# Will this change to a Trainium2 kernel pass its check?

The kernel runs 3 model parts in a row (pe, gru, lumina) on the 8 cores of one Trainium2 chip. It is written with Tile and Bass and kept as a source tree under src/, which a build step joins into one file. The check builds it, runs it in the instruction-level simulator with the race detector on, and compares the outputs with a reference. The source before the change passes.

## The change

~~~diff
--- a/src/pe/attention.py
+++ b/src/pe/attention.py
@@ -4,10 +4,12 @@
 PIECES = ((0, 640), (640, 640))
 BANKS_MAX, BANKS_SCORE, BANKS_OUT = (0, 2), (4, 5), (6, 7)
 JOBS = [(j, h) for j in range(len(CHUNKS)) for h in range(2)]
+LEAD = 3
+LATER = (1, 2, 3)
 class State:
     def __init__(self):
         self.max_ring, self.score_ring = softmax.Pass(BANKS_MAX), softmax.Pass(BANKS_SCORE)
-        self.rows, self.weighed, self.logs, self.divided = {}, {}, {}, {}
+        self.rows, self.scored, self.weighed, self.logs, self.inverse, self.divided = {}, {}, {}, {}, {}, {}
 def max_units(k, s, job):
     sb, nc = k.sb, k.nc
     j, h = job
@@ -22,27 +24,22 @@
         mark = k.dve.mark(nc.vector.reduce_max(out=m, in_=sb.pe_m2[:, h, 0:tiles], axis=AXIS.X))
         s.rows[job] = softmax.max_rows(k, m, mark, tiles, s.max_ring, sb.pe_qa[64:65, h, t0 : t0 + n])
     return [lambda t=t, i=i: unit(t, i) for t in range(tiles) for i in range(2)] + [finish]
-def weigh(k, s, job, beside):
-    sb = k.sb
-    j, h = job
+def score(k, s, job, t):
+    sb, (j, h) = k.sb, job
     _, _, t0, n, _, _ = CHUNKS[j]
     probs = (sb.pe_PT0, sb.pe_PT1)[h]
-    out = sb.bank(BANKS_OUT[h])[:, 0:n]
-    scored, beside = {}, list(beside)
-    k.pe.after(k.act, s.rows[job])
-    for t in range(TILES + 2):
-        if t < TILES:
-            free = (k.pe, s.weighed.get((j - 1, h, t)))
-            scored[t] = softmax.score_unit(k, s.score_ring, sb.pe_qa[:, h, t0 : t0 + n], sb.pe_ka[:, h, t * P : (t + 1) * P], n, SCALE, probs[:, t, 0:n], free)
-        if beside:
-            beside.pop(0)()
-        if t >= 2:
-            u = t - 2
-            if u == 0:
-                k.pe.after(k.dve, s.divided.get((j - 1, h)))
-            s.weighed[j, h, u] = softmax.value_unit(k, out, sb.pe_va[:, u, h * P : h * P + P], probs[:, u, 0:n], scored[u], u == 0, u == TILES - 1)
-    for rest in beside:
-        rest()
+    if t == 0:
+        k.pe.after(k.act, s.rows[job])
+    free = (k.pe, s.weighed.get((j - 1, h, t)))
+    s.scored[job, t] = softmax.score_unit(k, s.score_ring, sb.pe_qa[:, h, t0 : t0 + n], sb.pe_ka[:, h, t * P : (t + 1) * P], n, SCALE, probs[:, t, 0:n], free)
+def value(k, s, job, t):
+    sb, (j, h) = k.sb, job
+    n = CHUNKS[j][3]
+    probs = (sb.pe_PT0, sb.pe_PT1)[h]
+    if t == 0:
+        k.pe.after(k.dve, s.divided.get((j - 1, h)))
+        k.pe.after(k.act, s.logs.get((j - 1, h)))
+    s.weighed[j, h, t] = softmax.value_unit(k, sb.bank(BANKS_OUT[h])[:, 0:n], sb.pe_va[:, t, h * P : h * P + P], probs[:, t, 0:n], s.scored[job, t], t == 0, t == TILES - 1)
 def log_sums(k, s, job):
     j, h = job
     n = CHUNKS[j][3]
@@ -50,22 +47,22 @@
     k.act.after(k.pe, s.weighed[j, h, TILES - 1])
     k.act.after(k.dve, s.divided.get((j - 1, 1)))
     s.logs[job] = k.act.mark(softmax.log(k, k.sb.pe_ln[mine, 0:n], k.sb.bank(BANKS_OUT[h])[sums, 0:n]))
+def invert(k, s, j):
+    n = CHUNKS[j][3]
+    for h in range(2):
+        k.act.after(k.act, s.logs[j, h])
+    s.inverse[j] = k.act.mark(softmax.inverse(k, k.sb.pe_rl[:, 0:n], k.sb.pe_ln[:, 0:n]))
 def divide(k, s, j):
     sb, nc = k.sb, k.nc
     _, _, _, n, each, own = CHUNKS[j]
+    k.dve.after(k.act, s.inverse[j])
     for h in range(2):
-        k.act.after(k.act, s.logs[j, h])
-    inverse = k.act.mark(softmax.inverse(k, sb.pe_rl[:, 0:n], sb.pe_ln[:, 0:n]))
-    def scale():
-        k.dve.after(k.act, inverse)
-        for h in range(2):
-            mine = softmax.halves(h == 1)[0]
-            src = sb.bank(BANKS_OUT[h])[mine, 0:n].rearrange("p (c w) -> p c w", w=each)
-            rec = sb.pe_rl[mine, 0:n].rearrange("p (c w) -> p c w", w=each)
-            s.divided[j, h] = k.dve.mark(nc.vector.tensor_mul(sb.pe_mix[mine, :, own : own + each], src, rec))
-        k.pool.after(k.dve, s.divided[j, 1])
-        k.x.scatter(f"mix{j}", sb.pe_mixall[:, :, own : own + each], sb.pe_mix[:, :, own : own + each])
-    return scale
+        mine = softmax.halves(h == 1)[0]
+        src = sb.bank(BANKS_OUT[h])[mine, 0:n].rearrange("p (c w) -> p c w", w=each)
+        rec = sb.pe_rl[mine, 0:n].rearrange("p (c w) -> p c w", w=each)
+        s.divided[j, h] = k.dve.mark(nc.vector.tensor_mul(sb.pe_mix[mine, :, own : own + each], src, rec))
+    k.pool.after(k.dve, s.divided[j, 1])
+    k.x.scatter(f"mix{j}", sb.pe_mixall[:, :, own : own + each], sb.pe_mix[:, :, own : own + each])
 def run(k, p):
     s = State()
     last = len(CHUNKS) - 1
@@ -75,18 +72,25 @@
     k.pe.after(k.dve, p.values[last])
     k.pe.after(k.pool, p.blank)
     tables.use(k, tables.ATTENTION)
-    for unit in max_units(k, s, JOBS[0]):
-        unit()
-    scale = None
-    for i, job in enumerate(JOBS):
-        beside = max_units(k, s, JOBS[i + 1]) if i + 1 < len(JOBS) else []
-        if scale:
-            beside.insert(min(2, len(beside)), scale)
-            scale = None
-        weigh(k, s, job, beside)
-        log_sums(k, s, job)
-        if job[1] == 1:
-            scale = divide(k, s, job[0])
-    scale()
+    maxes = [call for job in JOBS for call in max_units(k, s, job)]
+    units = [(job, t) for job in JOBS for t in range(TILES)]
+    later = {}
+    for _ in range(9 + LEAD):
+        maxes.pop(0)()
+    for i in range(len(units) + 2 + LATER[-1]):
+        if i < len(units):
+            score(k, s, *units[i])
+        if maxes:
+            maxes.pop(0)()
+        if 2 <= i < len(units) + 2:
+            job, t = units[i - 2]
+            value(k, s, job, t)
+            if t == TILES - 1:
+                later.setdefault(i + LATER[0], []).append(lambda job=job: log_sums(k, s, job))
+                if job[1] == 1:
+                    later.setdefault(i + LATER[1], []).append(lambda j=job[0]: invert(k, s, j))
+                    later.setdefault(i + LATER[2], []).append(lambda j=job[0]: divide(k, s, j))
+        for call in later.pop(i, ()):
+            call()
     return s
 
~~~

## Review

The diff reorders score, value, log, inverse and divide calls in src/pe/attention.py. This read of the unchanged file asks how the maximum units and the bank tuples stand before the change, and which marks each step waits for.

~~~text
$ cat -n src/pe/attention.py | sed -n '1,80p'
1	from src.common import softmax, tables
2	from src.common.names import AXIS, P
3	from src.pe.config import CHUNKS, SCALE, TILES
4	PIECES = ((0, 640), (640, 640))
5	BANKS_MAX, BANKS_SCORE, BANKS_OUT = (0, 2), (4, 5), (6, 7)
6	JOBS = [(j, h) for j in range(len(CHUNKS)) for h in range(2)]
7	class State:
8	    def __init__(self):
9	        self.max_ring, self.score_ring = softmax.Pass(BANKS_MAX), softmax.Pass(BANKS_SCORE)
10	        self.rows, self.weighed, self.logs, self.divided = {}, {}, {}, {}
11	def max_units(k, s, job):
12	    sb, nc = k.sb, k.nc
13	    j, h = job
14	    _, _, t0, n, _, _ = CHUNKS[j]
15	    tiles = n // P
16	    def unit(t, i):
17	        k0, width = PIECES[i]
18	        softmax.max_unit(k, s.max_ring, sb.pe_qa[:, h, t0 + t * P : t0 + (t + 1) * P], sb.pe_ka[:, h], k0, width, sb.pe_m2[:, h, t, i : i + 1])
19	    def finish():
20	        m = sb.pe_m1[:, h, 0:tiles]
21	        k.dve.after(*s.max_ring.read[s.max_ring.count - 1])
22	        mark = k.dve.mark(nc.vector.reduce_max(out=m, in_=sb.pe_m2[:, h, 0:tiles], axis=AXIS.X))
23	        s.rows[job] = softmax.max_rows(k, m, mark, tiles, s.max_ring, sb.pe_qa[64:65, h, t0 : t0 + n])
24	    return [lambda t=t, i=i: unit(t, i) for t in range(tiles) for i in range(2)] + [finish]
25	def weigh(k, s, job, beside):
26	    sb = k.sb
27	    j, h = job
28	    _, _, t0, n, _, _ = CHUNKS[j]
29	    probs = (sb.pe_PT0, sb.pe_PT1)[h]
30	    out = sb.bank(BANKS_OUT[h])[:, 0:n]
31	    scored, beside = {}, list(beside)
32	    k.pe.after(k.act, s.rows[job])
33	    for t in range(TILES + 2):
34	        if t < TILES:
35	            free = (k.pe, s.weighed.get((j - 1, h, t)))
36	            scored[t] = softmax.score_unit(k, s.score_ring, sb.pe_qa[:, h, t0 : t0 + n], sb.pe_ka[:, h, t * P : (t + 1) * P], n, SCALE, probs[:, t, 0:n], free)
37	        if beside:
38	            beside.pop(0)()
39	        if t >= 2:
40	            u = t - 2
41	            if u == 0:
42	                k.pe.after(k.dve, s.divided.get((j - 1, h)))
43	            s.weighed[j, h, u] = softmax.value_unit(k, out, sb.pe_va[:, u, h * P : h * P + P], probs[:, u, 0:n], scored[u], u == 0, u == TILES - 1)
44	    for rest in beside:
45	        rest()
46	def log_sums(k, s, job):
47	    j, h = job
48	    n = CHUNKS[j][3]
49	    mine, sums = softmax.halves(h == 1)
50	    k.act.after(k.pe, s.weighed[j, h, TILES - 1])
51	    k.act.after(k.dve, s.divided.get((j - 1, 1)))
52	    s.logs[job] = k.act.mark(softmax.log(k, k.sb.pe_ln[mine, 0:n], k.sb.bank(BANKS_OUT[h])[sums, 0:n]))
53	def divide(k, s, j):
54	    sb, nc = k.sb, k.nc
55	    _, _, _, n, each, own = CHUNKS[j]
56	    for h in range(2):
57	        k.act.after(k.act, s.logs[j, h])
58	    inverse = k.act.mark(softmax.inverse(k, sb.pe_rl[:, 0:n], sb.pe_ln[:, 0:n]))
59	    def scale():
60	        k.dve.after(k.act, inverse)
61	        for h in range(2):
62	            mine = softmax.halves(h == 1)[0]
63	            src = sb.bank(BANKS_OUT[h])[mine, 0:n].rearrange("p (c w) -> p c w", w=each)
64	            rec = sb.pe_rl[mine, 0:n].rearrange("p (c w) -> p c w", w=each)
65	            s.divided[j, h] = k.dve.mark(nc.vector.tensor_mul(sb.pe_mix[mine, :, own : own + each], src, rec))
66	        k.pool.after(k.dve, s.divided[j, 1])
67	        k.x.scatter(f"mix{j}", sb.pe_mixall[:, :, own : own + each], sb.pe_mix[:, :, own : own + each])
68	    return scale
69	def run(k, p):
70	    s = State()
71	    last = len(CHUNKS) - 1
72	    for i in range(len(CHUNKS)):
73	        for which in range(2):
74	            k.pe.after(p.turns[i, which].adder, p.turns[i, which].done)
75	    k.pe.after(k.dve, p.values[last])
76	    k.pe.after(k.pool, p.blank)
77	    tables.use(k, tables.ATTENTION)
78	    for unit in max_units(k, s, JOBS[0]):
79	        unit()
80	    scale = None
~~~

Those lines show pe_m2, pe_m1 and qa row 64 written per half, and that the old log waits on value and divided. The next question is what softmax.max_unit, max_rows, score_unit, value_unit, log and inverse in src/common/softmax.py wait for, and how Pass counts ring slots.

~~~text
$ cat -n src/common/softmax.py | sed -n '1,80p'
1	from src.common.names import ACT, AXIS, P
2	class Pass:
3	    def __init__(self, banks):
4	        self.banks, self.count, self.written, self.read = banks, 0, {}, {}
5	    def take(self, k):
6	        u = self.count
7	        self.count += 1
8	        if u >= len(self.banks):
9	            k.pe.after(*self.read[u - len(self.banks)])
10	        return u, self.banks[u % len(self.banks)]
11	def max_unit(k, ring, q, keys, k0, n, out):
12	    nc = k.nc
13	    u, bank = ring.take(k)
14	    ps = k.sb.bank(bank, 2)
15	    for at in range(0, n, 512):
16	        m = min(512, n - at)
17	        inst = nc.tensor.matmul(ps[:, at : at + m], lhsT=q, rhs=keys[:, k0 + at : k0 + at + m], start=True, stop=True)
18	    ring.written[u] = k.pe.mark(inst)
19	    k.dve.after(k.pe, ring.written[u])
20	    ring.read[u] = (k.dve, k.dve.mark(nc.vector.reduce_max(out=out, in_=ps[:, 0:n], axis=AXIS.X)))
21	def max_rows(k, m, mark, count, ring, q_row):
22	    nc = k.nc
23	    u, bank = ring.take(k)
24	    ps = k.sb.bank(bank)[64:65, 0 : count * P]
25	    k.pe.after(k.dve, mark)
26	    for i in range(count):
27	        inst = nc.tensor.matmul(ps[:, i * P : (i + 1) * P], lhsT=m[:, i : i + 1], rhs=k.sb.k_minus[:, :], start=True, stop=True)
28	    ring.written[u] = k.pe.mark(inst)
29	    k.act.after(k.pe, ring.written[u])
30	    ring.read[u] = (k.act, k.act.mark(nc.scalar.copy(q_row, ps)))
31	    return ring.read[u][1]
32	def score_unit(k, ring, q, keys, n, scale, probs, probs_free):
33	    nc = k.nc
34	    u, bank = ring.take(k)
35	    ps = k.sb.bank(bank)[:, 0:n]
36	    ring.written[u] = k.pe.mark(nc.tensor.matmul(ps, lhsT=keys, rhs=q, start=True, stop=True))
37	    k.act.after(k.pe, ring.written[u])
38	    k.act.after(*probs_free)
39	    ring.read[u] = (k.act, k.act.mark(nc.scalar.activation(out=probs, in_=ps, func=ACT.Exp, scale=scale)))
40	    return ring.read[u][1]
41	def value_unit(k, out, values, probs, probs_mark, first, last):
42	    k.pe.after(k.act, probs_mark)
43	    return k.pe.mark(k.nc.tensor.matmul(out, lhsT=values, rhs=probs, start=first, stop=last))
44	def halves(odd):
45	    return (slice(64, 128), slice(0, 64)) if odd else (slice(0, 64), slice(64, 128))
46	def log(k, out, sums):
47	    return k.nc.scalar.activation(out=out, in_=sums, func=ACT.Ln)
48	def inverse(k, out, logs):
49	    return k.nc.scalar.activation(out=out, in_=logs, func=ACT.Exp, scale=-1.0)
~~~

The read of src/pe/attention.py left the values of CHUNKS, TILES and SCALE unshown, since they come from src/pe/config.py. This grep asks what CHUNKS and TILES hold, so that the unit counts of the maxima and of the scores can be worked out.

~~~text
$ grep -rnE . src/pe/config.py
1:from src.common.names import CORES, P
2:TOKENS, WIDTH, HIDDEN = 1280, 1024, 4096
3:KC = WIDTH // P
4:HEAD = 64
5:TILES = TOKENS // P
6:OWN = TOKENS // CORES
7:SLOTS = 16
8:EPS = 1e-5
9:SCALE = 0.125
10:CHUNKS = ((0, 4, 0, 512, 64, 0), (4, 4, 512, 512, 64, 64), (8, 2, 1024, 256, 32, 128))
11:def columns(ap, chunk):
12:    _, blocks, at, n, _, _ = chunk
13:    return ap[:, at : at + n].rearrange("p (c i b) -> p i c b", c=CORES, i=blocks)
~~~

softmax.py lines 41-43 show value_unit waiting for its probabilities' mark only; config.py lines 5 and 10 give TILES 10 and three CHUNKS. The changed value(j,0,0) runs at i=20j+2, divide(j-1) at 20j+4, so divided.get may yield None. Which file defines after?

~~~text
$ grep -rnE 'def (after|mark|bank|scatter)\b' src
src/common/arena.py:31:    def bank(self, first, count=1):
src/common/lines.py:7:    def mark(self, inst):
src/common/lines.py:15:    def after(self, line, value):
src/common/exchange.py:16:    def scatter(self, key, dst, src, behind=None):
~~~

The grep placed mark and after in src/common/lines.py at lines 7 and 15. This read asks whether after raises, waits or does nothing when divided.get gives None, which decides if value(j,0,0) keeps any wait on divide.

~~~text
$ cat -n src/common/lines.py | sed -n '1,50p'
1	class Line:
2	    def __init__(self, tc, engine, name):
3	        self.e, self.name = engine, name
4	        self.sem = tc.alloc_semaphore(f"line_{name}")
5	        self.n = 0
6	        self.seen = {}
7	    def mark(self, inst):
8	        inst.then_inc(self.sem, 1)
9	        self.n += 1
10	        return self.n
11	    def chain(self, inst):
12	        value = self.mark(inst)
13	        self.after(self, value)
14	        return value
15	    def after(self, line, value):
16	        if value and self.seen.get(line.name, 0) < value:
17	            self.e.wait_ge(line.sem, value)
18	            self.seen[line.name] = value
19	class Batch:
20	    def __init__(self, tc, name):
21	        self.name, self.sem, self.n = name, tc.alloc_semaphore(f"batch_{name}"), 0
22	    def load(self, engine, out, in_):
23	        engine.dma_start(out=out, in_=in_).then_inc(self.sem, 16)
24	        self.n += 16
25	        return self
26	    def done(self, line):
27	        if line.seen.get(self.name, 0) < self.n:
28	            line.e.wait_ge(self.sem, self.n)
29	            line.seen[self.name] = self.n
~~~

lines.py lines 15-18 answer: a None value emits no wait and raises nothing, so value(1,0,0) loses its wait for divide(0). The next question is whether bank(6) maps to fixed PSUM bytes for each chunk, with no rotation that would part the two chunks.

~~~text
$ cat -n src/common/arena.py | sed -n '1,60p'
1	from src.common.names import BF, F32, P
2	FIRST, END = 16512, 229344
3	BANK = 512
4	STAGES = ("start", "qkv", "att", "wo", "up", "down", "gru", "gru_out", "l_in", "l_qkv", "l_att", "l_wo", "l_ff", "l_down", "end")
5	WIDTH = {BF: 2, F32: 4}
6	def row_bytes(shape, dtype):
7	    n = WIDTH[dtype]
8	    for d in shape[1:]:
9	        n *= d
10	    return n
11	def clash(a, b):
12	    (_, at_a, shape_a, type_a, from_a, to_a), (_, at_b, shape_b, type_b, from_b, to_b) = a, b
13	    bytes_meet = at_a < at_b + row_bytes(shape_b, type_b) and at_b < at_a + row_bytes(shape_a, type_a)
14	    stage = STAGES.index
15	    return bytes_meet and stage(from_a) <= stage(to_b) and stage(from_b) <= stage(to_a)
16	class Arena:
17	    def __init__(self, nc, rows):
18	        self.rows = list(rows)
19	        for i, a in enumerate(self.rows):
20	            assert a[1] % 32 == 0 and FIRST + a[1] + row_bytes(a[2], a[3]) <= END, a
21	            for b in self.rows[:i]:
22	                assert not clash(a, b), (a, b)
23	        self._whole = {}
24	        for name, at, shape, dtype, _, _ in self.rows:
25	            self._whole[name] = nc.alloc_sbuf_tensor_at(name, list(shape), dtype, offset=FIRST + at)
26	            setattr(self, name, self._whole[name])
27	        self._psum = nc.alloc_psum_tensor("psum_banks", [P, 8 * BANK], F32)
28	    def whole(self, names):
29	        shapes = {name: shape for name, _, shape, _, _, _ in self.rows}
30	        return [*(self._whole[n][tuple(slice(None) for _ in shapes[n])] for n in names), self._psum[:, :]]
31	    def bank(self, first, count=1):
32	        return self._psum[:, first * BANK : (first + count) * BANK]
33	    def bank_bf(self, first, count=1):
34	        return self.bank(first, count).bitcast(BF)
~~~

arena.py lines 31-32 give bank(6) the same PSUM columns for every chunk, so chunk 1's first value matmuls land on bank 6, which divide(0) still has to read. Where do the library sources or docs say how the race detector treats unordered PSUM accesses from different engines?

~~~text
$ grep -rnE '[Rr]ace.?(detect|condition|check)|data race' lib/concourse
(library or docs, not printed)
~~~

The grep showed line 1412 of bass.py turning race detection on by default. It pointed to line 2 of race_detector.pyi. What does that file say of unordered PSUM accesses from different engines?

~~~text
$ cat -n lib/concourse/race_detector.pyi | sed -n '1,70p'
(library or docs, not printed)
~~~

race_detector.pyi lines 44-49 show that two engines meeting unordered in one PSUM bank and partition quadrant raise a RaceCondition subclass; the fuller list of comparisons was not shown. Besides that hazard, which code outside attention.py uses the State fields, the mix tiles or pe_rl and pe_ln?

~~~text
$ grep -rnE '\.(divided|weighed|logs|inverse|scored|rows)\b|pe_rl|pe_ln|pe_mix|pe_m[12]\b|attention\.|"mix|f"mix' src
src/pe/first.py:21:    norm.rows(k, n, 0)
src/pe/first.py:23:    norm.rows(k, n, 1)
src/pe/first.py:30:            norm.rows(k, n, t)
src/pe/norm.py:7:        self.stats, self.roots, self.rows, self.turned, self.copied = {}, {}, {}, {}, {}
src/pe/norm.py:27:    s.rows[t] = k.dve.mark(
src/pe/norm.py:34:    k.pe.after(k.dve, s.rows[t])
src/pe/output.py:25:        k.dve.after(k.pe, attention.weighed[2, h, 9])
src/pe/output.py:28:        k.x.arrived(k.pe, f"mix{j}")
src/pe/output.py:37:            inst = nc.tensor.matmul(ps, lhsT=sb.w_o[:, r, m * P : (m + 1) * P], rhs=sb.pe_mixall[:, r], start=(r == 0), stop=(r == KC - 1))
src/pe/layer.py:36:        k.stream.push(key, out, in_, [(k.dve, k.norms.rows[TILES - 1])])
src/pe/layer.py:41:    s = attention.run(k, projected)
src/pe/layer.py:48:            k.pe.after(k.dve, s.divided[2, 1])
src/pe/plan.py:23:    ("pe_mixall", A0 + 49664, (P, 8, 160), BF, "start", "wo"),
src/pe/plan.py:29:    ("pe_m2", A0 + 20480, (P, 2, 4, 2), F32, "att", "att"),
src/pe/plan.py:30:    ("pe_m1", A0 + 20608, (P, 2, 4), F32, "att", "att"),
src/pe/plan.py:31:    ("pe_ln", A0 + 20672, (P, 512), F32, "att", "att"),
src/pe/plan.py:32:    ("pe_rl", A0 + 22720, (P, 512), F32, "att", "att"),
src/pe/plan.py:33:    ("pe_mix", A0 + 24768, (P, 8, 160), BF, "att", "wo"),
src/pe/attention.py:10:        self.rows, self.weighed, self.logs, self.divided = {}, {}, {}, {}
src/pe/attention.py:18:        softmax.max_unit(k, s.max_ring, sb.pe_qa[:, h, t0 + t * P : t0 + (t + 1) * P], sb.pe_ka[:, h], k0, width, sb.pe_m2[:, h, t, i : i + 1])
src/pe/attention.py:20:        m = sb.pe_m1[:, h, 0:tiles]
src/pe/attention.py:22:        mark = k.dve.mark(nc.vector.reduce_max(out=m, in_=sb.pe_m2[:, h, 0:tiles], axis=AXIS.X))
src/pe/attention.py:23:        s.rows[job] = softmax.max_rows(k, m, mark, tiles, s.max_ring, sb.pe_qa[64:65, h, t0 : t0 + n])
src/pe/attention.py:32:    k.pe.after(k.act, s.rows[job])
src/pe/attention.py:35:            free = (k.pe, s.weighed.get((j - 1, h, t)))
src/pe/attention.py:42:                k.pe.after(k.dve, s.divided.get((j - 1, h)))
src/pe/attention.py:43:            s.weighed[j, h, u] = softmax.value_unit(k, out, sb.pe_va[:, u, h * P : h * P + P], probs[:, u, 0:n], scored[u], u == 0, u == TILES - 1)
src/pe/attention.py:50:    k.act.after(k.pe, s.weighed[j, h, TILES - 1])
src/pe/attention.py:51:    k.act.after(k.dve, s.divided.get((j - 1, 1)))
src/pe/attention.py:52:    s.logs[job] = k.act.mark(softmax.log(k, k.sb.pe_ln[mine, 0:n], k.sb.bank(BANKS_OUT[h])[sums, 0:n]))
src/pe/attention.py:57:        k.act.after(k.act, s.logs[j, h])
src/pe/attention.py:58:    inverse = k.act.mark(softmax.inverse(k, sb.pe_rl[:, 0:n], sb.pe_ln[:, 0:n]))
src/pe/attention.py:64:            rec = sb.pe_rl[mine, 0:n].rearrange("p (c w) -> p c w", w=each)
src/pe/attention.py:65:            s.divided[j, h] = k.dve.mark(nc.vector.tensor_mul(sb.pe_mix[mine, :, own : own + each], src, rec))
src/pe/attention.py:66:        k.pool.after(k.dve, s.divided[j, 1])
src/pe/attention.py:67:        k.x.scatter(f"mix{j}", sb.pe_mixall[:, :, own : own + each], sb.pe_mix[:, :, own : own + each])
src/gru/layer.py:29:    late = output.rows(k, g, 4, 2, 0, [(k.dve, g.mul_n[5])], sb.g_y1[:, 1])
src/gru/layer.py:30:    return g, late, lambda: output.rows(k, g, 0, 4, 2, [(k.act, g.sig_z[5])], sb.g_y1[:, 0])
src/schedule.py:16:            wide, narrow = mlp.rows(k, y)
src/common/arena.py:18:        self.rows = list(rows)
(46 lines in all)
~~~

The grep named users outside: output.py line 25 takes weighed[2, h, 9], output.py line 28 awaits the mix transfers, layer.py line 48 takes divided[2, 1]. This read asks whether layer.py line 41 and the lines after it use those marks only once run has returned, so that the later divide leaves them set.

~~~text
$ cat -n src/pe/layer.py | sed -n '28,60p'
28	    loads.x[TILES - 1].done(k.sp)
29	    for key, out, in_ in (*load.output_weights(k), *load.up_weights(k), *load.down_weights(k)[:4]):
30	        k.stream.push(key, out, in_)
31	    projected = first.run(k, loads)
32	    for which in range(2):
33	        k.sp.after(projected.turns[2, which].adder, projected.turns[2, which].done)
34	    load.own_rows(k, loads.own)
35	    for key, out, in_ in load.down_weights(k)[4:]:
36	        k.stream.push(key, out, in_, [(k.dve, k.norms.rows[TILES - 1])])
37	    for key, out, in_ in lumina_load.mod_weights(k)[:1]:
38	        k.stream.push(key, out, in_, [(k.pe, projected.last)])
39	    k.cols = vectors.turn(k, loads.late, project.BANK_SPARE)
40	    silu = mod.condition(k, (k.pool, k.cols))
41	    s = attention.run(k, projected)
42	    warm(k, 5, 12)
43	    x_mark = output.own_transposed(k, loads.own, (2, 3), (s.max_ring.read[s.max_ring.count - 1],) * 2)
44	    for key, out, in_ in lumina_load.mod_weights(k)[1:]:
45	        k.stream.push(key, out, in_, [(k.dve, x_mark)])
46	    def idle(i):
47	        if i == 0:
48	            k.pe.after(k.dve, s.divided[2, 1])
49	            k.mod = mod.columns(k, silu, 0, 9)
50	        else:
51	            warm(k, 6, 8)
52	            mod.send(k, k.mod)
53	    h2 = output.run(k, x_mark, s, idle)
54	    tables.use(k, tables.GELU)
55	    act, x2_mark = mlp.up(k, h2)
56	    tables.use(k, tables.GATES)
57	    for line in (k.act, k.dve):
58	        k.x.departed(line, k.x.sent)
59	    gru_layer.prefetch(k)
60	    lumina_layer.prefetch_early(k)
~~~

The state grep showed divide handing its data to k.x.scatter under the mix keys, and an earlier grep placed scatter at src/common/exchange.py line 16. Does scatter depend on the order in which the calls for mix0, mix1 and mix2 are made, or on anything the later divide moves?

~~~text
$ cat -n src/common/exchange.py | sed -n '1,50p'
1	class Exchange:
2	    def __init__(self, tc, nc):
3	        self.tc, self.nc = tc, nc
4	        self.left, self.sent = tc.alloc_semaphore("exchange_left"), 0
5	        self.came = {}
6	    def send(self, key, dst, src, behind=None, **pattern):
7	        if behind:
8	            self.arrived(*behind)
9	        sem = self.tc.alloc_semaphore(f"came_{key}")
10	        self.nc.gpsimd.remote_dma_broadcast_einops(dst, src, sem, self.left, **pattern)
11	        self.sent += self.nc.gpsimd.remote_dma_broadcast_local_sem_inc
12	        self.came[key] = (sem, 16)
13	        return self.sent
14	    def gather(self, key, dst, src, behind=None):
15	        return self.send(key, dst, src, behind, repeat="R p f -> S p R f")
16	    def scatter(self, key, dst, src, behind=None):
17	        return self.send(key, dst, src, behind, rearrange="R p S f -> S p R f")
18	    def arrived(self, line, key):
19	        sem, value = self.came[key]
20	        if line.seen.get(key, 0) < value:
21	            line.e.wait_ge(sem, value)
22	            line.seen[key] = value
23	    def departed(self, line, sent):
24	        if line.seen.get("left", 0) < sent:
25	            line.e.wait_ge(self.left, sent)
26	            line.seen["left"] = sent
~~~

layer.py line 41 completes attention.run before line 48 takes divided[2, 1], and exchange.py lines 6-13 make a semaphore per key and read no divide mark, so neither depends on call order beyond that. What decides is the wait lost between divide(0) and value(1,0,0). What does the check report?

## Verdict

1. The change moves scores, values, logs, inverse and divide into one loop; value trails score by 2, and log, invert and divide trail a job's last value by 1, 2 and 3.
2. Before: softmax.inverse ran right after the odd head's log, and scale sat at index min(2, len) of the next job's beside list. attention.py lines 37-43 ran it at t=2, before value u=0, whose wait at line 42 therefore had a mark.
3. Now: with TILES 10, the last value of job (0,1) is at i=39-20+2=21; log is at 22, invert at 23, divide(0) at 24. value(1,0,0) is at i=20+2=22, and t=1 and t=2 follow at 23 and 24, still ahead of divide(0). divided.get((0,0)) is None, and lines.py 15-18 then emit no wait.
4. value_unit (softmax.py 41-43) waits for the exponential's mark alone. The new logs wait guards the log's read, not divide's. BANKS_OUT[0] is bank 6 for both chunks (arena.py 31-32).
5. So PE overwrites bank 6 while DVE's tensor_mul still needs it; t=2 and t=3 are ordered neither way with it. race_detector.pyi 44-49 raises on this.
6. Closed: score's free mark exists (weighed 20 units earlier, trailing by 2); job 1's maxima finish at i=17-12=5, before its score at 10; log (1,0) at 32 finds divided[0, 1] from 24.
7. Weightiest: step 5, which fires as a data race, likely ahead of wrong values.

Forecast: data race.

## The check

~~~text
tile_stack_pe_gru_lumina.py: 44 modules, 1706 lines
E   concourse.bass_interp.WorkerRaceCondition: Worker process crashed during simulation: 1 (exit code 1), 2 (exit code 1), 3 (exit code 1), 4 (exit code 1), 5 (exit code 1), 6 (exit code 1), 7 (exit code 1), 8 (exit code 1)
E   Worker 1 raised bass_rust.PsumBankConflict: PSUM bank conflict (core 0): DVE READ(psum_banks) and the earlier PE WRITE(psum_banks) both use PSUM bank 6, partitions 0-31, and nothing orders them: the earlier instruction is PE instruction #419 and engine DVE is only synchronized with PE instructions through #414. Two engines may not access one 2048-byte PSUM bank within the same 32-partition quadrant at the same time, reads included and whether or not their bytes overlap (here partitions 0-127 on PE and 0-63 on DVE): the bank is one single-ported RAM per partition and the hardware does not arbitrate. On trn2 the NEFF runs to completion and NRT reports TRAINIUM_NC_ERROR_TYPE_PSUM_COLLISION (NRT_EXEC_COMPLETED_WITH_ERR, code 1004), a colliding read can return corrupted data and a colliding Activation or DVE write is mostly dropped; measured for every pairing of a PE write, an Activation read or write and a DVE read or write in one block, clean across quadrants and across banks. Order the two with a semaphore wait, or put them on different banks. (neuron-cc's scheduler fences such pai
E   Prior Instruction I-1252 :  PE Matmult out=[dt.float32@psum_banks_set+3072:[[4096, 128], [1, 512]]] in=[dt.bfloat16@timed_kernel/pe_PT0_137_set+1536:[[5120, 128], [1, 512]], dt.bfloat16@timed_kernel/pe_va_130_set+768:[[2560, 128], [1, 128]]] start_tensor_calc=False stop_tensor_calc=False tile_size=(128, 128) tile_position=(0, 0)  update:S[line_pe]++1 layer=timed_kernel
E   Current Instruction I-1239 : DVE TensorTensor wait:S[line_act]>=56 out=[dt.bfloat16@timed_kernel/pe_mix_143_set:[[1280, 64], [160, 8], [1, 64]]] in=[dt.float32@psum_banks_set+3072:[[4096, 64], [1, 512]], dt.float32@timed_kernel/pe_rl_142_set:[[512, 64], [1, 512]]] op=AluOpType.mult  update:S[line_dve]++1 layer=timed_kernel
E   Prior WRITE AP: PhysicalAccessPattern(ap=[[4096, 128], [1, 512]], offset=3072, dtype=dt.float32, dynamic_ap_info=None, memref='psum_banks', memsetref='psum_banks_set', shape_register=None, bass_ap=None)
E   Current READ AP: PhysicalAccessPattern(ap=[[4096, 64], [1, 512]], offset=3072, dtype=dt.float32, dynamic_ap_info=None, memref='psum_banks', memsetref='psum_banks_set', shape_register=None, bass_ap=None)
E   Prior Instruction Traceback:
E     File "test_sim_stack_pe_gru_lumina.py", line 1161, in test_tile_stack_pe_gru_lumina
E       _rtest()
E     File "test_sim_stack_pe_gru_lumina.py", line 867, in test_tile_stack_pe_gru_lumina
E       _ret = tile_stack_pe_gru_lumina_kernel(tc, ins, outs)
E     File "src/main.py:35, in tile_stack_pe_gru_lumina_kernel
E       schedule__run(k)
E     File "src/schedule.py:12, in schedule__run
E       y, entry = pe_layer__run(k)
E     File "src/pe/layer.py:41, in pe_layer__run
E       s = pe_attention__run(k, projected)
E     File "src/pe/attention.py:87, in pe_attention__run
E       pe_attention__value(k, s, job, t)
E     File "src/pe/attention.py:42, in pe_attention__value
E       s.weighed[j, h, t] = common_softmax__value_unit(k, sb.bank(pe_attention__BANKS_OUT[h])[:, 0:n], sb.pe_va[:, t, h * common_names__P : h * common_names__P + common_names__P], probs[:, t, 0:n], s.scored[job, t], t == 0, t == pe_config__TILES - 1)
E     File "src/common/softmax.py:43, in common_softmax__value_unit
E       return k.pe.mark(k.nc.tensor.matmul(out, lhsT=values, rhs=probs, start=first, stop=last))
E   Current Instruction Traceback:
E     File "test_sim_stack_pe_gru_lumina.py", line 1161, in test_tile_stack_pe_gru_lumina
E       _rtest()
E     File "test_sim_stack_pe_gru_lumina.py", line 867, in test_tile_stack_pe_gru_lumina
E       _ret = tile_stack_pe_gru_lumina_kernel(tc, ins, outs)
E     File "src/main.py:35, in tile_stack_pe_gru_lumina_kernel
E       schedule__run(k)
E     File "src/schedule.py:12, in schedule__run
E       y, entry = pe_layer__run(k)
E     File "src/pe/layer.py:41, in pe_layer__run
E       s = pe_attention__run(k, projected)
E     File "src/pe/attention.py:94, in pe_attention__run
E       call()
E     File "src/pe/attention.py:92, in <lambda>
E       later.setdefault(i + pe_attention__LATER[2], []).append(lambda j=job[0]: pe_attention__divide(k, s, j))
E     File "src/pe/attention.py:63, in pe_attention__divide
E       s.divided[j, h] = k.dve.mark(nc.vector.tensor_mul(sb.pe_mix[mine, :, own : own + each], src, rec))
E   (The other workers' errors are in this exception's `raised`, and on stderr.)
1 failed
~~~

## Finding the cause

The check reported PsumBankConflict: DVE tensor_mul of divide against value's PE matmul in bank 6, with DVE synchronized only through PE #414 while the writer is #419. This read asks how the changed run times value and divide in attention.py, so that the first half of each later chunk can be held back.

~~~text
$ cat -n src/pe/attention.py | sed -n '27,96p'
27	def score(k, s, job, t):
28	    sb, (j, h) = k.sb, job
29	    _, _, t0, n, _, _ = CHUNKS[j]
30	    probs = (sb.pe_PT0, sb.pe_PT1)[h]
31	    if t == 0:
32	        k.pe.after(k.act, s.rows[job])
33	    free = (k.pe, s.weighed.get((j - 1, h, t)))
34	    s.scored[job, t] = softmax.score_unit(k, s.score_ring, sb.pe_qa[:, h, t0 : t0 + n], sb.pe_ka[:, h, t * P : (t + 1) * P], n, SCALE, probs[:, t, 0:n], free)
35	def value(k, s, job, t):
36	    sb, (j, h) = k.sb, job
37	    n = CHUNKS[j][3]
38	    probs = (sb.pe_PT0, sb.pe_PT1)[h]
39	    if t == 0:
40	        k.pe.after(k.dve, s.divided.get((j - 1, h)))
41	        k.pe.after(k.act, s.logs.get((j - 1, h)))
42	    s.weighed[j, h, t] = softmax.value_unit(k, sb.bank(BANKS_OUT[h])[:, 0:n], sb.pe_va[:, t, h * P : h * P + P], probs[:, t, 0:n], s.scored[job, t], t == 0, t == TILES - 1)
43	def log_sums(k, s, job):
44	    j, h = job
45	    n = CHUNKS[j][3]
46	    mine, sums = softmax.halves(h == 1)
47	    k.act.after(k.pe, s.weighed[j, h, TILES - 1])
48	    k.act.after(k.dve, s.divided.get((j - 1, 1)))
49	    s.logs[job] = k.act.mark(softmax.log(k, k.sb.pe_ln[mine, 0:n], k.sb.bank(BANKS_OUT[h])[sums, 0:n]))
50	def invert(k, s, j):
51	    n = CHUNKS[j][3]
52	    for h in range(2):
53	        k.act.after(k.act, s.logs[j, h])
54	    s.inverse[j] = k.act.mark(softmax.inverse(k, k.sb.pe_rl[:, 0:n], k.sb.pe_ln[:, 0:n]))
55	def divide(k, s, j):
56	    sb, nc = k.sb, k.nc
57	    _, _, _, n, each, own = CHUNKS[j]
58	    k.dve.after(k.act, s.inverse[j])
59	    for h in range(2):
60	        mine = softmax.halves(h == 1)[0]
61	        src = sb.bank(BANKS_OUT[h])[mine, 0:n].rearrange("p (c w) -> p c w", w=each)
62	        rec = sb.pe_rl[mine, 0:n].rearrange("p (c w) -> p c w", w=each)
63	        s.divided[j, h] = k.dve.mark(nc.vector.tensor_mul(sb.pe_mix[mine, :, own : own + each], src, rec))
64	    k.pool.after(k.dve, s.divided[j, 1])
65	    k.x.scatter(f"mix{j}", sb.pe_mixall[:, :, own : own + each], sb.pe_mix[:, :, own : own + each])
66	def run(k, p):
67	    s = State()
68	    last = len(CHUNKS) - 1
69	    for i in range(len(CHUNKS)):
70	        for which in range(2):
71	            k.pe.after(p.turns[i, which].adder, p.turns[i, which].done)
72	    k.pe.after(k.dve, p.values[last])
73	    k.pe.after(k.pool, p.blank)
74	    tables.use(k, tables.ATTENTION)
75	    maxes = [call for job in JOBS for call in max_units(k, s, job)]
76	    units = [(job, t) for job in JOBS for t in range(TILES)]
77	    later = {}
78	    for _ in range(9 + LEAD):
79	        maxes.pop(0)()
80	    for i in range(len(units) + 2 + LATER[-1]):
81	        if i < len(units):
82	            score(k, s, *units[i])
83	        if maxes:
84	            maxes.pop(0)()
85	        if 2 <= i < len(units) + 2:
86	            job, t = units[i - 2]
87	            value(k, s, job, t)
88	            if t == TILES - 1:
89	                later.setdefault(i + LATER[0], []).append(lambda job=job: log_sums(k, s, job))
90	                if job[1] == 1:
91	                    later.setdefault(i + LATER[1], []).append(lambda j=job[0]: invert(k, s, j))
92	                    later.setdefault(i + LATER[2], []).append(lambda j=job[0]: divide(k, s, j))
93	        for call in later.pop(i, ()):
94	            call()
95	    return s
~~~

layer.py line 53 passes the attention state to output.run and the earlier grep showed output.py line 25 using it and line 28 awaiting the mix transfers. The question for this grep is which waits output.py makes on PE, DVE and PSUM after attention ends, should later values move relative to divide.

~~~text
$ grep -rnE 'after|bank|arrived|weighed|idle|def ' src/pe/output.py
6:def own_transposed(k, batch, banks, free):
10:        ps = sb.bank_bf(banks[half])[:, 0 : 4 * OWN].rearrange("p (k t) -> p k t", k=4)
11:        k.pe.after(*free[half])
16:        k.dve.after(k.pe, k.pe.mark(inst))
19:def run(k, x_mark, attention, idle):
22:    k.dve.after(k.dve, x_mark)
23:    k.dve.after(k.pool, k.cols)
25:        k.dve.after(k.pe, attention.weighed[2, h, 9])
28:        k.x.arrived(k.pe, f"mix{j}")
31:    k.pe.after(k.dve, x_mark)
34:        ps = sb.bank(BANKS[m % 4])[:, 0:OWN]
35:        k.pe.after(k.dve, read.get(m - 4))
38:        k.dve.after(k.pe, k.pe.mark(inst))
39:        k.dve.after(k.dve, added)
43:        k.act.after(k.dve, read[m])
48:        sb.k_eps[:, 0:1], BANKS_NORM, sb.pe_h2[:, :, :], lambda i: vectors.col(k, "pe_g_m", i), lambda i: vectors.col(k, "pe_b_m", i), idle,
~~~

attention.py lines 85-94 show every value two steps behind its score and divide three steps behind a chunk's last value; output.py line 25 takes weighed[2, h, 9], unaffected by a delay in earlier chunks' order. Does holding the first half of each later chunk until divide has been called clear the conflict?

PsumBankConflict names DVE's tensor_mul (attention.py line 63, divide) reading PSUM bank 6 while PE matmul #419 (softmax.py line 43, from value) writes it; DVE is synchronized with PE only through #414. Value trails score by 2, so value(1,0,0) is called at i=20+2=22. The last value of chunk 0 is at i=39-20+2=21, and LATER[2]=3 puts divide(0) at i=21+3=24. At line 40 divided.get((0, 0)) is therefore None, and lines.py 16 emits no wait. Chunk 1's first matmuls thus enter bank 6 ahead of the division of chunk 0. The change's LATER delay, used at line 92, with the fixed lag of line 86 set it off. The same offsets recur for chunk 2: value at 42, divide(1) at 44.

~~~diff
--- a/src/pe/attention.py
+++ b/src/pe/attention.py
@@ -74,7 +74,10 @@
     tables.use(k, tables.ATTENTION)
     maxes = [call for job in JOBS for call in max_units(k, s, job)]
     units = [(job, t) for job in JOBS for t in range(TILES)]
-    later = {}
+    later, due = {}, {}
+    for u, (job, t) in enumerate(units):
+        lag = 2 + LATER[-1] if job[0] > 0 and job[1] == 0 else 2
+        due.setdefault(u + lag, []).append((job, t))
     for _ in range(9 + LEAD):
         maxes.pop(0)()
     for i in range(len(units) + 2 + LATER[-1]):
@@ -82,8 +85,7 @@
             score(k, s, *units[i])
         if maxes:
             maxes.pop(0)()
-        if 2 <= i < len(units) + 2:
-            job, t = units[i - 2]
+        for job, t in due.get(i, ()):
             value(k, s, job, t)
             if t == TILES - 1:
                 later.setdefault(i + LATER[0], []).append(lambda job=job: log_sums(k, s, job))
~~~

The check should pass. value(1,0,0) moves to i=20+2+3=25 and value(2,0,0) to 45, each after its divide at 24 and 44, so divided.get returns a mark and PE waits for DVE; scores, maxima and the delayed log, invert and divide keep their places except the log of the held half.

~~~text
tile_stack_pe_gru_lumina.py: 44 modules, 1708 lines
Relative error of output 0 in the simulator: 2.944e-03
Relative error of output 1 in the simulator: 3.911e-03
Relative error of output 2 in the simulator: 4.379e-03
1 passed
~~~

The fix was run again with one part left out at a time (lines of the changed kernel):
- src/pe/attention.py:77: needed; without it: E   NameError: name 'due' is not defined
- src/pe/attention.py:85: needed; without it: E   concourse.bass_interp.WorkerRaceCondition: Worker process crashed during simulation: 1 (exit code 1), 2 (exit code 1), 3 (exit code 1), 4 (exit code 1), 5 (exit code 1), 6 (exit code 1), 7 (exit c

## Why

In src/pe/attention.py the change calls value(1,0,0) at i=22 but divide(0) only at i=24, so s.divided.get((0, 0)) gives None and Line.after in src/common/lines.py emits no wait. PE's value matmuls of chunk 1 then go into PSUM bank 6 without that wait for the DVE tensor_mul that reads chunk 0's result there; the check raised PsumBankConflict between that read and PE instruction #419. The patch calls value(1,0,0) at i=25, after divide(0), and the check passed; without its part at line 85 a WorkerRaceCondition came back. The patch moved the call and restored the wait together, so the runs do not separate the two.

In this kernel, issuing a chunk's division before the next chunk's first value matmul into the same bank gave that matmul a mark to wait for and held; issuing it afterwards left no mark and failed.

Read before the verdict: src/pe/attention.py:1-80, src/common/softmax.py:1-80, src/common/lines.py:1-50, src/common/arena.py:1-60, lib/concourse/race_detector.pyi:1-70, src/pe/layer.py:28-60, src/common/exchange.py:1-50.
